# Will this change to a Trainium2 kernel pass its check?

The kernel runs 3 model parts in a row (w2v, aftf, olmo1) on the 8 cores of one Trainium2 chip. It is written with Tile and Bass and kept as a source tree under src/, which a build step joins into one file. The check builds it, runs it in the instruction-level simulator with the race detector on, and compares the outputs with a reference. The source before the change passes.

## The change

~~~diff
--- a/src/aftf/plan.py
+++ b/src/aftf/plan.py
@@ -6,7 +6,7 @@
     "wq2": (22 * KB, (128, 8, 128), BF16, 6, 10),
     "wk2": (24 * KB, (128, 8, 128), BF16, 6, 10),
     "wv2": (20 * KB, (128, 8, 128), BF16, 6, 10),
-    "wup2": (26 * KB, (128, 8, 512), BF16, 6, 14),
+    "wup2": (26 * KB, (128, 8, 512), BF16, 3, 14),
     "wdn2": (34 * KB, (128, 4, 1024), BF16, 6, 14),
     "wo2": (165 * KB, (128, 8, 1024), BF16, 9, 12),
     "x1_s": (123 * KB + 512, (128, 8, 64), BF16, 8, 10),
@@ -30,7 +30,7 @@
     "bo2": (199 * KB, (64, 1024), BF16, 5, 8),
     "bd2": (201 * KB, (64, 1024), BF16, 5, 15),
     "vec2": (197 * KB + 160, (128, 40), F32, 0, 15),
-    "rows2": (32 * KB + 256, (1, 4992), BF16, 0, 5),
+    "rows2": (34 * KB, (1, 4992), BF16, 0, 5),
     "stg2": (197 * KB + 512, (128, 3, 16), F32, 4, 15),
     "negmax": (198 * KB + 512, (128, 8), F32, 0, 10),
     "bkrow": (198 * KB + 128, (1, 128), BF16, 0, 10),
--- a/src/schedule.py
+++ b/src/schedule.py
@@ -31,14 +31,14 @@
     qkv.zeros(K)
     load_(K, "late_rows", load.late_rows(K) + aftf_load.rows(K))
     K.read_rank()
-    with exchange.round_of(K, 6, "h0_1", "mixA_d", "mixB_d", "hA_d", "pA_d0", "pA_d1"):
+    with exchange.round_of(K, 5, "h0_1", "mixA_d", "hA_d", "pA_d0", "pA_d1"):
         w2v_enter.rows_first(K)
         gather(K, "h0_1", "h0_s")
         both = attend.Attend(K, (w2v.A, w2v.B))
         rest = qkv.Rest(K, load.project(K) + load.kept(K) + load.up(K) + load.down(K) + load.after(K) + olmo1_load.vectors(K))
         attend.steps(K, both, 12, rest, head=lambda s: w2v_enter.tiles(K, s))
         scatter(K, "mixA_d", "mixA_s")
-        attend.steps(K, both, 3, rest, kept=attend.FLIPS, loads={0: olmo1_load.gate_up(K, "up00", "up01", "gate00"), 2: olmo1_load.gate_up(K, "gate01")})
+        attend.steps(K, both, 3, rest, kept=attend.FLIPS, loads={0: aftf_load.up(K) + olmo1_load.gate_up(K, "up00", "up01")})
         project.matmuls(K, A)
         project.statistics(K, A)
         aftf_load.columns(K)
@@ -51,23 +51,23 @@
         olmo1_load.cast(K)
         fold = olmo1_fold.Fold(K, 0)
         olmo1_fold.steps(K, fold)
-        mlp.run(K, A, range(4), range(4), dve=False, loads=aftf_load.positions(K) + aftf_load.early(K) + aftf_load.after(K) + aftf_load.up(K))
+        mlp.run(K, A, range(4), range(4), dve=False, loads=olmo1_load.gate_up(K, "gate00", "gate01") + aftf_load.early(K) + aftf_load.positions(K) + aftf_load.after(K))
         scatter(K, "pA_d0", "pA_s0")
         mlp.run(K, A, downs=range(4, 8), dve=False)
         pA = scatter(K, "pA_d1", "pA_s1", later=True)
-        attend.steps(K, both, 6)
-        near.weigh(K)
+        attend.steps(K, both, 6, rest)
         pA()
+    with exchange.round_of(K, 6, "mixB_d", "x1_d", "hB_d", "mix2_d", "h2_d0", "h2_d1"):
         scatter(K, "mixB_d", "mixB_s")
-    with exchange.round_of(K, 5, "x1_d", "hB_d", "mix2_d", "h2_d0", "h2_d1"):
         finish.run(K, A, ("stg2", 0), aftf_load.late(K)[:1])
-        near.flip(K)
         enter.run(K, a["yA"])
         project.columns(K, aftf_groups.ENTER)
         x1 = gather(K, "x1_d", "x1_s", later=True)
         enter.residual(K, a["yA"])
         project.matmuls(K, B)
+        near.weigh(K)
         project.statistics(K, B)
+        near.flip(K)
         project.norm(K, B)
         project.columns(K, B)
         x1()
@@ -88,12 +88,12 @@
         mlp.run(K, B, (3,), (0, 1), dve=False)
     with exchange.round_of(K, 7, "p2_0_d0", "p2_0_d1", "z3_d", "pB_d0", "pB_d1", "y0_root", "y1_root0"):
         stores.send_stripes(K, a["y0_root"], w2v.A.stripes, a["yA"])
-        mlp.run(K, C, range(4), range(4), loads=olmo1_load.gate_up(K, "gate10", "up10"))
+        mlp.run(K, C, range(4), range(4), loads=olmo1_load.gate_up(K, "gate10"))
         scatter(K, "p2_0_d0", "p2_0_s0")
         mlp.run(K, C, downs=range(4, 8))
         scatter(K, "p2_0_d1", "p2_0_s1")
         mlp.run(K, B, downs=(2, 3, 4))
-        finish.run(K, C, ("stg2", 2), olmo1_load.gate_up(K, "gate11"))
+        finish.run(K, C, ("stg2", 2), olmo1_load.gate_up(K, "up10", "gate11"))
         olmo1_enter.run(K, a["y2"])
         mlp.run(K, B, downs=(5, 6))
         olmo1_enter.columns(K)
@@ -101,31 +101,35 @@
         mlp.run(K, B, downs=(7,))
         mlp.run(K, D, range(4))
         tables.load(K, ACTF.Silu)
-        olmo1_fold.steps(K, olmo1_fold.Fold(K, 1))
+        fold = olmo1_fold.Fold(K, 1)
+        olmo1_fold.steps(K, fold, 9)
         z3()
         scatter(K, "pB_d0", "pB_s0")
         scatter(K, "pB_d1", "pB_s1")
         stores.send_rows(K, a["y1_root0"], a["y2"][0:32, :])
-        for q in range(2):
-            gateup.quarter(K, q, () if q else olmo1_load.down(K, "dn00", "dn01", "dn10", "dn11"))
+        gateup.quarter(K, 0, olmo1_load.down(K, "dn00", "dn01", "dn10", "dn11"))
+        olmo1_fold.steps(K, fold, 4)
+        gateup.quarter(K, 1)
+        olmo1_fold.steps(K, fold)
+        finish.run(K, B)
     names = ("p2_1_d0", "p2_1_d1", "p3_d0", "p3_d1", "y0_root", "y1_root1", "y2_root0", "y2_root1")
     with exchange.round_of(K, 8, *names):
-        for q in range(2, 4):
-            gateup.quarter(K, q)
+        stores.send_stripes(K, a["y0_root"], w2v.B.stripes, a["yB"])
+        gateup.quarter(K, 2)
+        gateup.quarter(K, 3)
         down.residual(K)
         stores.store(K, *stores.stripe_moves(K, a["y0_root"], w2v.A.stripes), (K.outs[1][0:256, :], a["y1_root0"][:, :]))
         mlp.run(K, D, downs=range(8))
         scatter(K, "p2_1_d0", "p2_1_s0")
         scatter(K, "p2_1_d1", "p2_1_s1")
-        finish.run(K, B)
-        stores.send_stripes(K, a["y0_root"], w2v.B.stripes, a["yB"])
+        stores.store(K, *stores.stripe_moves(K, a["y0_root"], w2v.B.stripes))
         for c in range(4):
             down.part(K, c)
             if c > 1:
                 scatter(K, f"p3_d{c - 2}", f"p3_s{c - 2}")
-        stores.store(K, *stores.stripe_moves(K, a["y0_root"], w2v.B.stripes))
-        finish.run(K, D)
-        stores.send_rows(K, a["y1_root1"], a["y2"][32:64, :])
+            if c == 2:
+                finish.run(K, D)
+                stores.send_rows(K, a["y1_root1"], a["y2"][32:64, :])
         down.total(K, 0)
         stores.send_rows(K, a["y2_root0"], a["y3_0"][:, :])
         down.total(K, 1)
--- a/src/w2v/qkv.py
+++ b/src/w2v/qkv.py
@@ -39,7 +39,7 @@
     return cols.rearrange("p (i two) -> p i two", two=2)[:, :, odd]
 class Rest:
     CHUNKS = {2: (2, 1), 3: (2, 1), 4: (2, 1), 5: (2, 1), 8: (1, 1), 9: (1, 0), 12: (0, 1), 13: (0, 1), 14: (0, 1)}
-    WARM = {0: 3, 1: 7, 6: 2, 7: 2}
+    WARM = {0: 3, 1: 7, 6: 2, 7: 2, 20: 3, 21: 3, 22: 3, 23: 2}
     NEEDS = (5, 10, 11, 15)
     def __init__(self, K, loads):
         self.K, self.h0, self.h1, self.marks, self.loads = K, K.A["h0_0"], K.A["h0_1"], [], loads
@@ -53,7 +53,7 @@
         if not place and i in self.NEEDS:
             s.pe.wait(*self.marks)
         if place == 2 and i in self.WARM:
-            bank = 7 if 5 < i < 12 else 5
+            bank = 7 if i > 5 else 5
             s.pe.wait(*self.free[bank])
             warm.matmuls(K, K.A.bank(bank), self.WARM[i])
             s.last(s.pe, K.A["ident"], K.A.pair[bank // 2])
~~~

## Review

The diff changes two placements in src/aftf/plan.py (wup2's start phase 6 to 3, rows2's offset to 34 KB). What are the fields of a plan entry, and which aftf tiles lie beside wup2 and rows2?

~~~text
$ cat -n src/aftf/plan.py | sed -n '1,60p'
1	from src.common.types import BF16, F32
2	KB = 1024
3	PLAN = {
4	    "pos": (42 * KB, (128, 4, 512), BF16, 6, 9),
5	    "nearT": (156 * KB + 256, (128, 1280), BF16, 8, 10),
6	    "wq2": (22 * KB, (128, 8, 128), BF16, 6, 10),
7	    "wk2": (24 * KB, (128, 8, 128), BF16, 6, 10),
8	    "wv2": (20 * KB, (128, 8, 128), BF16, 6, 10),
9	    "wup2": (26 * KB, (128, 8, 512), BF16, 6, 14),
10	    "wdn2": (34 * KB, (128, 4, 1024), BF16, 6, 14),
11	    "wo2": (165 * KB, (128, 8, 1024), BF16, 9, 12),
12	    "x1_s": (123 * KB + 512, (128, 8, 64), BF16, 8, 10),
13	    "x1_d": (135 * KB, (128, 8, 512), BF16, 7, 10),
14	    "heT": (62 * KB, (128, 512), BF16, 10, 10),
15	    "hvT": (63 * KB, (128, 512), BF16, 10, 10),
16	    "sig": (64 * KB, (128, 512), BF16, 10, 10),
17	    "heN": (65 * KB, (128, 4, 128), BF16, 10, 10),
18	    "hvN": (66 * KB, (128, 4, 128), BF16, 10, 10),
19	    "rden": (114 * KB, (128, 512), F32, 10, 10),
20	    "mix2_s": (119 * KB, (128, 8, 64), BF16, 10, 12),
21	    "mix2_d": (120 * KB, (128, 8, 64), BF16, 10, 12),
22	    "xC": (110 * KB, (64, 1024), F32, 8, 15),
23	    "zg2": (205 * KB, (64, 1024), BF16, 8, 15),
24	    **{f"h2_s{h}": (124 * KB + 512 + 512 * h, (128, 8, 32), BF16, 12, 14) for h in range(2)},
25	    **{f"h2_d{h}": ((127 + 4 * h) * KB, (128, 8, 256), BF16, 10, 14) for h in range(2)},
26	    **{f"hid2_{h}": ((155 + 2 * h) * KB, (128, 4, 256), BF16, 14, 14) for h in range(2)},
27	    **{f"p2_{h}_s{j}": ((165 + 8 * h + 2 * j) * KB, (128, 8, 128), BF16, 14, 15) for h in range(2) for j in range(2)},
28	    **{f"p2_{h}_d{j}": ((169 + 8 * h + 2 * j) * KB, (128, 8, 128), BF16, 13, 15) for h in range(2) for j in range(2)},
29	    "y2": (42 * KB, (64, 1024), BF16, 15, 17),
30	    "bo2": (199 * KB, (64, 1024), BF16, 5, 8),
31	    "bd2": (201 * KB, (64, 1024), BF16, 5, 15),
32	    "vec2": (197 * KB + 160, (128, 40), F32, 0, 15),
33	    "rows2": (32 * KB + 256, (1, 4992), BF16, 0, 5),
34	    "stg2": (197 * KB + 512, (128, 3, 16), F32, 4, 15),
35	    "negmax": (198 * KB + 512, (128, 8), F32, 0, 10),
36	    "bkrow": (198 * KB + 128, (1, 128), BF16, 0, 10),
37	}
~~~

The entries show offset, shape, type and two phase numbers: wup2 covers 26 to 34 KB, rows2 now 34 KB to 34816 + 9984 = 44800 bytes, with phases 0 to 5, and pos at 42 KB starts at 6. The diff's w2v names (w2v.A, w2v/qkv.py) lead to the w2v plan: which w2v tiles lie in 26 to 43.75 KB in phases 0 to 6?

~~~text
$ cat -n src/w2v/plan.py | sed -n '1,70p'
1	from src.common.types import BF16, F32
2	KB = 1024
3	PLAN = {
4	    **{f"xt{t}": ((46 + 2 * t) * KB, (128, 1024), BF16, 0, 0) for t in range(5)},
5	    "xe1": (56 * KB, (80, 1024), BF16, 0, 0),
6	    "sq": (147 * KB + 512, (128, 4, 1024), BF16, 0, 0),
7	    "h0_s": (58 * KB, (128, 8, 80), BF16, 0, 1),
8	    "h0_0": (0, (128, 8, 640), BF16, 0, 2),
9	    "h0_1": (10 * KB, (128, 8, 640), BF16, 0, 2),
10	    "wq1": (121 * KB, (128, 8, 128), BF16, 0, 2),
11	    "wk1": (123 * KB, (128, 8, 128), BF16, 0, 2),
12	    "wv1": (125 * KB, (128, 8, 128), BF16, 0, 2),
13	    "vT": (190 * KB, (128, 640), BF16, 1, 2),
14	    "qA": (135 * KB, (128, 512), BF16, 0, 6),
15	    "qB": (136 * KB, (128, 768), BF16, 0, 6),
16	    "kT0": (137 * KB + 512, (128, 1280), BF16, 0, 6),
17	    "kT1": (156 * KB + 256, (128, 1280), BF16, 0, 7),
18	    "v": (140 * KB, (128, 10, 128), BF16, 0, 6),
19	    "p0": (142 * KB + 512, (128, 640), BF16, 2, 6),
20	    "p1": (142 * KB + 1792, (128, 640), BF16, 2, 6),
21	    "p2": (142 * KB + 3072, (128, 640), BF16, 2, 6),
22	    "p3": (142 * KB + 4352, (128, 640), BF16, 2, 6),
23	    **{f"pT{i}": ((181 * KB, 147 * KB + 512)[i // 2] + 4480 * (i % 2), (128, 5, 448), BF16, 2, 6) for i in range(4)},
24	    "wo1": (70 * KB, (128, 8, 1024), BF16, 0, 7),
25	    "wup1": (86 * KB, (128, 8, 512), BF16, 0, 9),
26	    "wdn1": (94 * KB, (128, 4, 1024), BF16, 0, 11),
27	    "xA": (102 * KB, (64, 1024), F32, 0, 8),
28	    "xB": (106 * KB, (96, 1024), F32, 0, 13),
29	    "xAb": (110 * KB, (64, 1024), BF16, 0, 5),
30	    "xBb": (195 * KB, (96, 1024), BF16, 0, 9),
31	    "mixA_s": (114 * KB, (128, 8, 64), BF16, 2, 4),
32	    "mixA_d": (115 * KB, (128, 8, 64), BF16, 0, 4),
33	    "mixB_s": (116 * KB, (128, 8, 96), BF16, 3, 7),
34	    "mixB_d": (117 * KB + 512, (128, 8, 96), BF16, 0, 7),
35	    "hA_s": (121 * KB, (128, 8, 64), BF16, 4, 6),
36	    "hB_s": (122 * KB, (128, 8, 96), BF16, 7, 9),
37	    "hA_d": (127 * KB, (128, 8, 512), BF16, 0, 6),
38	    "hB_d": (143 * KB, (128, 8, 768), BF16, 7, 9),
39	    "hidA": (159 * KB, (128, 4, 512), BF16, 6, 6),
40	    "hidB": (159 * KB, (128, 4, 768), BF16, 9, 11),
41	    **{f"pA_s{h}": (165 * KB + 4096 * h, (128, 8, 256), BF16, 6, 8) for h in range(2)},
42	    **{f"pA_d{h}": (173 * KB + 4096 * h, (128, 8, 256), BF16, 0, 8) for h in range(2)},
43	    **{f"pB_s{h}": (181 * KB + 6144 * h, (128, 8, 384), BF16, 11, 13) for h in range(2)},
44	    **{f"pB_d{h}": (143 * KB + 6144 * h, (128, 8, 384), BF16, 11, 13) for h in range(2)},
45	    "yA": (193 * KB, (64, 1024), BF16, 8, 10),
46	    "yB": (195 * KB, (96, 1024), BF16, 13, 14),
47	    "rows0": (22 * KB, (1, 2304), BF16, 0, 0),
48	    "rows1": (27 * KB, (1, 2688), BF16, 0, 1),
49	    "vec0": (198 * KB + 576, (128, 18), F32, 0, 2),
50	    "vec1": (197 * KB, (128, 40), F32, 0, 13),
51	    "bo1": (66 * KB, (1, 1024), BF16, 0, 7),
52	    "bd1": (68 * KB, (96, 1024), BF16, 0, 13),
53	    "st1": (62 * KB + 512, (128, 6, 16), F32, 0, 1),
54	    "stg1": (197 * KB + 768, (128, 2, 16), F32, 4, 13),
55	    "att1": (63 * KB, (128, 22, 4), F32, 2, 6),
56	    "zg": (64 * KB, (96, 1024), BF16, 4, 7),
57	}
~~~

With the diff, the aftf plan has wup2 at 26 to 34 KB and rows2 at 34 to 43.75 KB. The loads gate00, gate01, up00, up01 and gate10, up10 in the diff belong to olmo1: which of its tiles lie in these bytes, and in which phases do the weight slots start and end?

~~~text
$ cat -n src/olmo1/plan.py | sed -n '1,60p'
1	from src.common.types import BF16, F32
2	KB = 1024
3	AT = {"gate00": 0, "gate01": 8, "up00": 46, "up01": 54, "gate10": 16, "gate11": 86, "up10": 8, "up11": 54}
4	SPAN = {"gate00": (3, 15), "up00": (3, 15), "gate01": (3, 6), "up01": (3, 6), "gate10": (13, 16), "up10": (8, 16), "gate11": (13, 16), "up11": (8, 16)}
5	DOWN = {"dn00": (70, 13), "dn01": (78, 13), "dn10": (165, 16), "dn11": (26, 16)}
6	PLAN = {
7	    **{n: (o * KB, (128, 8, 512), BF16, *SPAN[n]) for n, o in AT.items()},
8	    **{n: (o * KB, (128, 2, 2048), BF16, since, 17) for n, (o, since) in DOWN.items()},
9	    **{f"ft0{i}": ((16 + i) * KB, (128, 512), BF16, 6, 12) for i in range(3)},
10	    **{f"ft1{i}": ((102 + i) * KB, (128, 512), BF16, 9, 16) for i in range(3)},
11	    "z3_s": (67 * KB, (128, 8, 32), BF16, 15, 16),
12	    "z3_d": (135 * KB, (128, 8, 256), BF16, 11, 16),
13	    **{f"hid3_s{q}": ((62 + q) * KB, (128, 2, 256), BF16, 16, 17) for q in range(4)},
14	    "sg0": (193 * KB, (128, 256), F32, 16, 16),
15	    "sg1": (194 * KB, (128, 256), F32, 16, 16),
16	    "y1T": (66 * KB, (128, 256), BF16, 15, 17),
17	    "p3_s0": (102 * KB, (128, 8, 384), BF16, 17, 17),
18	    "p3_s1": (114 * KB, (128, 8, 128), BF16, 17, 17),
19	    "p3_d0": (127 * KB, (128, 8, 384), BF16, 16, 17),
20	    "p3_d1": (133 * KB, (128, 8, 128), BF16, 16, 17),
21	    "y3T0": (67 * KB, (128, 384), BF16, 17, 17),
22	    "y3T1": (66 * KB + 512, (128, 128), BF16, 17, 17),
23	    "y3_0": (121 * KB, (32, 1536), BF16, 17, 17),
24	    "y3_1": (124 * KB, (32, 512), BF16, 17, 17),
25	    "vec3": (197 * KB + 320, (128, 16), F32, 0, 15),
26	    "vec3_b": (197 * KB + 384, (128, 16), BF16, 0, 5),
27	}
~~~

The printed plans put no w2v tile of phases 2 to 6 in 26 to 43.75 KB. rows1 fills 27 to 32.25 KB in phases 0 to 1 and rows2 lies clear of it; gate01 ends at 6. The diff moves gate00 and gate01 behind olmo1_fold.steps and splits Fold(K, 1): which tiles does Fold read and write, and how are steps counted?

~~~text
$ cat -n src/olmo1/fold.py | sed -n '1,60p'
1	from src.common.section import section
2	from src.common.types import ALU
3	class Fold:
4	    def __init__(self, K, c):
5	        self.K, self.c, self.i, self.scaled, self.added = K, c, 0, [], []
6	        self.todo = [(w, k) for w in ("up", "gate") for k in range(8)]
7	    def into(self, s):
8	        self.s = s
9	    def step(self):
10	        if self.i < len(self.todo):
11	            self.scaled.append(self.scale(*self.todo[self.i]))
12	        if 0 < self.i <= len(self.todo):
13	            self.add(*self.todo[self.i - 1])
14	        self.i += 1
15	    def scale(self, w, k):
16	        s, a, nc = self.s, self.K.A, self.K.nc
17	        high, g, t = a[f"{w}{self.c}1"], a["vec3"], a[f"ft{self.c}{self.i % 3}"]
18	        s.last(s.dve, high, g, t)
19	        s.dve.wait(*self.added[-2:-1])
20	        return s.dve.tick(nc.vector.tensor_scalar(out=t[:, :], in0=high[:, k, :], scalar1=g[:, 8 + k : 9 + k], scalar2=None, op0=ALU.mult))
21	    def add(self, w, k):
22	        s, a, nc = self.s, self.K.A, self.K.nc
23	        low, g, t = a[f"{w}{self.c}0"], a["vec3"], a[f"ft{self.c}{(self.i - 1) % 3}"]
24	        s.dve.wait(self.scaled[self.i - 1])
25	        s.last(s.dve, low, g, t)
26	        w_, gain = low[:, k, :], g[:, k : k + 1]
27	        step = nc.vector.scalar_tensor_tensor(out=w_, in0=w_, scalar=gain, in1=t[:, :], op0=ALU.mult, op1=ALU.add)
28	        self.added.append(s.dve.tick(step))
29	def steps(K, fold, n=None):
30	    left = len(fold.todo) + 1 - fold.i
31	    n = left if n is None else min(n, left)
32	    if not n:
33	        return
34	    with section(K, f"fold{fold.c}{fold.i}") as s:
35	        fold.into(s)
36	        for _ in range(n):
37	            fold.step()
~~~

The diff changes src/schedule.py throughout: what lies between the hunks (late rows, casts, mlp runs)?

~~~text
$ cat -n src/schedule.py | sed -n '1,80p'
1	from src.aftf import enter, mix, near
2	from src.aftf import groups as aftf_groups
3	from src.aftf import load as aftf_load
4	from src.aftf import plan as aftf_plan
5	from src.common import arena, consts, exchange, finish, mlp, project, stores, tables
6	from src.common.context import Kernel
7	from src.common.types import ACTF
8	from src.olmo1 import down, gateup
9	from src.olmo1 import enter as olmo1_enter
10	from src.olmo1 import fold as olmo1_fold
11	from src.olmo1 import load as olmo1_load
12	from src.olmo1 import plan as olmo1_plan
13	from src.w2v import attend, load, qkv
14	from src.w2v import enter as w2v_enter
15	from src.w2v import config as w2v
16	from src.w2v import plan as w2v_plan
17	from src.w2v.groups import GROUP
18	PLAN = {**consts.PLAN, **w2v_plan.PLAN, **aftf_plan.PLAN, **olmo1_plan.PLAN}
19	def run(tc, ins, outs):
20	    nc = tc.nc
21	    with nc.sbuf_tensor("arena", [128, arena.SIZE // 4], arena.F32) as slab:
22	        K = Kernel(tc, ins, outs, arena.Arena(nc, slab, PLAN))
23	        with tc.manual_schedule():
24	            stages(K)
25	def stages(K):
26	    a, load_ = K.A, K.stream.issue
27	    A, B, (C, D), P = GROUP["A"], GROUP["B"], aftf_groups.STRIPES, aftf_groups.PROJECT
28	    load_(K, "first", load.first(K))
29	    load.entered(K)
30	    consts.make(K)
31	    qkv.zeros(K)
32	    load_(K, "late_rows", load.late_rows(K) + aftf_load.rows(K))
33	    K.read_rank()
34	    with exchange.round_of(K, 6, "h0_1", "mixA_d", "mixB_d", "hA_d", "pA_d0", "pA_d1"):
35	        w2v_enter.rows_first(K)
36	        gather(K, "h0_1", "h0_s")
37	        both = attend.Attend(K, (w2v.A, w2v.B))
38	        rest = qkv.Rest(K, load.project(K) + load.kept(K) + load.up(K) + load.down(K) + load.after(K) + olmo1_load.vectors(K))
39	        attend.steps(K, both, 12, rest, head=lambda s: w2v_enter.tiles(K, s))
40	        scatter(K, "mixA_d", "mixA_s")
41	        attend.steps(K, both, 3, rest, kept=attend.FLIPS, loads={0: olmo1_load.gate_up(K, "up00", "up01", "gate00"), 2: olmo1_load.gate_up(K, "gate01")})
42	        project.matmuls(K, A)
43	        project.statistics(K, A)
44	        aftf_load.columns(K)
45	        project.norm(K, A)
46	        project.columns(K, A)
47	        gather(K, "hA_d", "hA_s")
48	        attend.steps(K, both, 5, rest)
49	        project.bias(K, A)
50	        tables.load(K, ACTF.Gelu_apprx_tanh)
51	        olmo1_load.cast(K)
52	        fold = olmo1_fold.Fold(K, 0)
53	        olmo1_fold.steps(K, fold)
54	        mlp.run(K, A, range(4), range(4), dve=False, loads=aftf_load.positions(K) + aftf_load.early(K) + aftf_load.after(K) + aftf_load.up(K))
55	        scatter(K, "pA_d0", "pA_s0")
56	        mlp.run(K, A, downs=range(4, 8), dve=False)
57	        pA = scatter(K, "pA_d1", "pA_s1", later=True)
58	        attend.steps(K, both, 6)
59	        near.weigh(K)
60	        pA()
61	        scatter(K, "mixB_d", "mixB_s")
62	    with exchange.round_of(K, 5, "x1_d", "hB_d", "mix2_d", "h2_d0", "h2_d1"):
63	        finish.run(K, A, ("stg2", 0), aftf_load.late(K)[:1])
64	        near.flip(K)
65	        enter.run(K, a["yA"])
66	        project.columns(K, aftf_groups.ENTER)
67	        x1 = gather(K, "x1_d", "x1_s", later=True)
68	        enter.residual(K, a["yA"])
69	        project.matmuls(K, B)
70	        project.statistics(K, B)
71	        project.norm(K, B)
72	        project.columns(K, B)
73	        x1()
74	        gather(K, "hB_d", "hB_s")
75	        project.bias(K, B)
76	        mix.run(K, aftf_load.late(K)[1:])
77	        scatter(K, "mix2_d", "mix2_s")
78	        tables.load(K, ACTF.Gelu_apprx_tanh)
79	        mlp.run(K, B, (0, 1))
80	        project.matmuls(K, P, aftf_load.down(K) + olmo1_load.gate_up(K, "up11"))
~~~

Fold.todo holds eight up blocks and then eight gate blocks. steps without n runs all; schedule.py lines 52-54 run it before the mlp.run that now issues gate00 and gate01, so scale and add touch both gate tiles beforehand. Does the arena hand out an unwritten tile, refuse it, or release the earlier owner, as h0_0 and h0_1 under 0 to 20 KB?

~~~text
$ cat -n src/common/arena.py | sed -n '1,80p'
1	from src.common.types import BF16, F32
2	SIZE = 207 * 1024
3	PAIRS = 4
4	ROOT = {"y0_root": [1280, 1024], "y1_root0": [256, 1024], "y1_root1": [256, 1024], "y2_root0": [256, 1536], "y2_root1": [256, 512]}
5	def width(shape, dtype):
6	    n = 4 if dtype == F32 else 2
7	    for d in shape[1:]:
8	        n *= d
9	    return n
10	def check(plan):
11	    rows = [(o, o + width(s, t), a, b, n) for n, (o, s, t, a, b) in plan.items()]
12	    for i, (lo, hi, a, b, n) in enumerate(rows):
13	        assert hi <= SIZE and lo % 32 == 0, f"{n} ends at {hi}"
14	        for lo2, hi2, a2, b2, n2 in rows[:i]:
15	            assert hi <= lo2 or hi2 <= lo or b < a2 or b2 < a, f"{n} and {n2} share bytes in stages {max(a, a2)}..{min(b, b2)}"
16	class Arena:
17	    def __init__(self, nc, slab, plan):
18	        check(plan)
19	        base = nc.lookup_mloc(slab).addr
20	        self.t = {n: nc.alloc_sbuf_tensor_at(n, list(s), t, offset=base + o) for n, (o, s, t, _, _) in plan.items()}
21	        for name, shape in ROOT.items():
22	            self.t[name] = nc.dram_tensor(name, shape, BF16)
23	        self.pair = [nc.alloc_psum_tensor(f"pair{i}", [128, 2, 512], F32) for i in range(PAIRS)]
24	    def __getitem__(self, name):
25	        return self.t[name]
26	    def bank(self, i):
27	        return self.pair[i // 2][:, i % 2, :]
28	    def half(self, i):
29	        return self.pair[i // 2][:, i % 2, :].bitcast(BF16)
~~~

Where is gate_up, the loader named in the diff, defined and called over the whole of src/, and does any other place load gate00 or gate01 or fold them?

~~~text
$ grep -rnE 'gate_up|gate0|"gate|gate\{|olmo1_fold|Fold\(|def last|def issue|def section' src
src/olmo1/gateup.py:7:    with section(K, f"gateup{q}") as s:
src/olmo1/gateup.py:10:            for i, w in enumerate(("gate", "up")):
src/olmo1/plan.py:3:AT = {"gate00": 0, "gate01": 8, "up00": 46, "up01": 54, "gate10": 16, "gate11": 86, "up10": 8, "up11": 54}
src/olmo1/plan.py:4:SPAN = {"gate00": (3, 15), "up00": (3, 15), "gate01": (3, 6), "up01": (3, 6), "gate10": (13, 16), "up10": (8, 16), "gate11": (13, 16), "up11": (8, 16)}
src/olmo1/fold.py:6:        self.todo = [(w, k) for w in ("up", "gate") for k in range(8)]
src/olmo1/load.py:6:def gate_up(K, *names):
src/schedule.py:10:from src.olmo1 import fold as olmo1_fold
src/schedule.py:41:        attend.steps(K, both, 3, rest, kept=attend.FLIPS, loads={0: olmo1_load.gate_up(K, "up00", "up01", "gate00"), 2: olmo1_load.gate_up(K, "gate01")})
src/schedule.py:52:        fold = olmo1_fold.Fold(K, 0)
src/schedule.py:53:        olmo1_fold.steps(K, fold)
src/schedule.py:80:        project.matmuls(K, P, aftf_load.down(K) + olmo1_load.gate_up(K, "up11"))
src/schedule.py:91:        mlp.run(K, C, range(4), range(4), loads=olmo1_load.gate_up(K, "gate10", "up10"))
src/schedule.py:96:        finish.run(K, C, ("stg2", 2), olmo1_load.gate_up(K, "gate11"))
src/schedule.py:104:        olmo1_fold.steps(K, olmo1_fold.Fold(K, 1))
src/common/section.py:25:    def last(self, clock, *tensors):
src/common/section.py:35:def section(K, name):
src/common/stream.py:18:    def issue(self, K, name, loads):
~~~

The function check in src/common/arena.py looks at the plan alone: the end and alignment of each tile, and overlaps in bytes and stages; Arena.__getitem__ returns a tile without asking whether it was written. Each gate0 tile is loaded only by the gate_up call that the diff moves. How does gate_up build its loads, and what does cast supply to Fold?

~~~text
$ cat -n src/olmo1/load.py | sed -n '1,50p'
1	def vectors(K):
2	    t = K.A["vec3_b"]
3	    return [(t, t[:, :].rearrange("p (h k) -> p h k", h=2), K.ins["olmo1_g_m"][:].rearrange("(h p k) -> p h k", h=2, k=8))]
4	def cast(K):
5	    K.nc.gpsimd.tensor_copy(K.A["vec3"][:, :], K.A["vec3_b"][:, :])
6	def gate_up(K, *names):
7	    loads = []
8	    for n in names:
9	        c, h, src = int(n[-2]), int(n[-1]), K.ins["olmo1_w_" + n[:-2]]
10	        rows = src[1024 * h : 1024 * h + 1024, 512 * c : 512 * c + 512]
11	        loads.append((K.A[n], K.A[n][:, :, :], rows.rearrange("(p k) n -> p k n", k=8)))
12	    return loads
13	def down(K, *names):
14	    loads = []
15	    for n in names:
16	        c, j = int(n[-2]), int(n[-1])
17	        rows = K.ins["olmo1_w_down"][512 * c : 512 * c + 512, :].rearrange("(p j) n -> p j n", j=4)
18	        for half in (slice(0, 1024), slice(1024, 2048)):
19	            loads.append((K.A[n], K.A[n][:, :, half], rows[:, 2 * j : 2 * j + 2, half]))
20	    return loads
~~~

src/ names gate_up at line 6 of src/olmo1/load.py and last at line 25 of src/common/section.py. What does last wait for?

~~~text
$ cat -n src/common/section.py | sed -n '1,60p'
1	from contextlib import contextmanager
2	ENGINES = ("tensor", "scalar", "vector", "gpsimd")
3	def whole(t):
4	    return t[tuple(slice(None) for _ in t.shape)]
5	class Clock:
6	    def __init__(self, section, engine, sem):
7	        self.section, self.engine, self.sem, self.n, self.seen = section, engine, sem, 0, {}
8	    def tick(self, step):
9	        step.then_inc(self.sem, 1)
10	        self.n += 1
11	        return self, self.n
12	    def wait(self, *marks):
13	        for clock, n in marks:
14	            if clock.section is self.section and self.seen.get(clock, 0) < n:
15	                self.seen[clock] = n
16	                self.engine.wait_ge(clock.sem, n)
17	class Section:
18	    def __init__(self, nc, sems, done):
19	        self.done, self.at_end, self.loads = done, {}, {}
20	        self.sp = Clock(self, nc.sync, None)
21	        self.clocks = [Clock(self, getattr(nc, e), sem) for e, sem in zip(ENGINES, sems)]
22	        self.pe, self.act, self.dve, self.pool = self.clocks
23	    def free(self, mark, *tensors):
24	        self.done.setdefault((mark[0].sem, mark[1]), []).extend(map(whole, tensors))
25	    def last(self, clock, *tensors):
26	        for t in tensors:
27	            self.at_end[clock, t.name] = t
28	    def close(self):
29	        for (clock, _), t in self.at_end.items():
30	            self.free((clock, clock.n), t)
31	        for c in self.clocks:
32	            if c.n:
33	                self.done.setdefault((c.sem, c.n), [])
34	@contextmanager
35	def section(K, name):
36	    done = {}
37	    with K.nc.named_scope(name), K.tc.tile_critical(name=name, done=done):
38	        s = Section(K.nc, K.sems, done)
39	        yield s
40	        s.close()
~~~

The grep found a function issue at line 18 of src/common/stream.py, and schedule.py line 26 takes K.stream.issue as load_. How are loads queued, and does a load given to a later mlp.run reach its queue before the earlier fold?

~~~text
$ cat -n src/common/stream.py | sed -n '1,60p'
1	from src.common.section import section, whole
2	RING = 8
3	class Stream:
4	    def __init__(self, tc):
5	        self.ring = [tc.alloc_semaphore(f"load{i}") for i in range(RING)]
6	        self.turn = 0
7	    def put(self, K, s, loads, *marks):
8	        s.sp.wait(*marks)
9	        for tensor, dst, src, *slow in loads:
10	            sem = self.ring[self.turn % RING]
11	            n = s.loads.get(sem.num, 0)
12	            if self.turn >= RING:
13	                K.nc.sync.wait_ge(sem, n)
14	            s.loads[sem.num] = n + 16
15	            K.nc.sync.dma_start(out=dst, in_=src, allow_slow_non_contiguous=bool(slow)).then_inc(sem, 16)
16	            s.done.setdefault((sem, n + 16), []).append(whole(tensor))
17	            self.turn += 1
18	    def issue(self, K, name, loads):
19	        with section(K, "load_" + name) as s:
20	            self.put(K, s, loads)
21	def folded(K, name, src, k=8):
22	    t = K.A[name]
23	    return t, whole(t), K.ins[src][:, :].rearrange("(p k) n -> p k n", k=k)
24	def blocked(K, name, src):
25	    t = K.A[name]
26	    return t, whole(t), K.ins[src][:, :].rearrange("(k p) n -> p k n", p=128)
~~~

The grep found a section name at line 7 and a loop over "gate" and "up" at line 10 of src/olmo1/gateup.py, and the diff places quarters 0 and 1 between parts of Fold(K, 1). Which gate and up tiles does each quarter read?

~~~text
$ cat -n src/olmo1/gateup.py | sed -n '1,45p'
1	from src.common.section import section
2	from src.common.types import ACTF, ALU
3	def quarter(K, q, loads=()):
4	    nc, a = K.nc, K.A
5	    z, hid = a["z3_d"], a[f"hid3_s{q}"]
6	    half = q // 2
7	    with section(K, f"gateup{q}") as s:
8	        for j in range(2):
9	            ps, sg = a.pair[j], a[f"sg{j}"]
10	            for i, w in enumerate(("gate", "up")):
11	                for c in range(8):
12	                    piece = a[f"{w}{half}0"]
13	                    lhsT = piece[:, c, :].rearrange("p (m j) -> p m j", j=4)[:, :, 2 * (q % 2) + j]
14	                    s.last(s.pe, piece)
15	                    step = nc.tensor.matmul(ps[:, i, 0:256], lhsT=lhsT, rhs=z[:, :, 32 * c : 32 * c + 32], start=c == 0, stop=c == 7)
16	                full = s.pe.tick(step)
17	                if s.pe.n == 1:
18	                    K.stream.put(K, s, loads, full)
19	                if i == 0:
20	                    s.act.wait(full)
21	                    ready = s.act.tick(nc.scalar.activation(out=sg[:, :], in_=ps[:, 0, 0:256], func=ACTF.Silu))
22	            s.dve.wait(full, ready)
23	            done = s.dve.tick(nc.vector.tensor_tensor(out=hid[:, j, :], in0=sg[:, :], in1=ps[:, 1, 0:256], op=ALU.mult))
24	            s.free(done, a.pair[j], sg)
25	        s.last(s.pe, z)
26	        s.last(s.dve, hid)
~~~

Each quarter reads gate and up of half q//2 with final 0, so quarters 0 and 1 do not touch Fold(K, 1)'s tiles. Section.last only records release marks, and put issues DMAs inside the section that calls it. How does the simulator treat a read of a tensor whose load is not yet issued?

~~~text
$ grep -rnE '[Uu]ninitiali[sz]ed|unwritten|before (it is |being )?written|never written|stale (read|data)|read.before.write' lib/concourse
(library or docs, not printed)
~~~

The stub bass_interp_rust.pyi, near line 462, says that reads of unwritten bytes or of another tensor's bytes raise unless the check is switched off. Not opened: near.weigh and near.flip, the banks of the new WARM steps, the round membership of mixB_d, and src/common/consts.py. Does the fold of gate01 at phase 6 stop the kernel with such a read?

## Verdict

1. The change drops gate00 and gate01 from the loads of schedule.py line 41 and gives them to mlp.run at line 54. The grep over src/ shows no other load of them.
2. Fold(K, 0) stands at lines 52-53. fold.py line 6 lists eight up and eight gate blocks; steps without n runs them all. scale (line 17) reads gate01 and add (lines 23-27) reads and rewrites gate00. Formerly the loads preceded the fold.
3. Now the fold precedes the loads. Arena.__getitem__ checks nothing, and section.last records only release marks. gate00 and gate01 cover 0 to 16 KB, the bytes of h0_0 and h0_1 (w2v/plan.py lines 8-9). The simulator's stub says that, with its check left on (the default), reading bytes last written through another tensor raises. This risk weighs most and should fire at the first gate scale. Without that check the later load would leave gate00 unfolded: wrong values.
4. wup2 (26-34 KB from stage 3) and rows2 (34816 to 44800 bytes, stages 0-5) meet no tile of the three printed plans; consts.PLAN was not read.
5. Splitting Fold(K, 1) is closed: gateup.py line 12 reads gate00 and up00 in quarters 0 and 1.
6. Still open are, among the parts not read, the bank 7 waits of WARM steps 20-23, near.weigh's and near.flip's moves, and mixB_d's change of round. Each is weighed as less likely to decide than step 3.

Forecast: bad read.

## The check

~~~text
tile_stack_w2v_aftf_olmo1.py: 39 modules, 1467 lines
E   concourse.bass_interp.WorkerFailure: Worker process crashed during simulation: 1 (exit code 1), 2 (exit code 1), 3 (exit code 1), 4 (exit code 1), 5 (exit code 1), 6 (exit code 1), 7 (exit code 1), 8 (exit code 1)
E   Worker 1 raised RuntimeError: Attempt to read data for sbuf tensor timed_kernel/gate01_206 (id: 119) accessed memory that's potentially conflicting with
E     - timed_kernel/h0_0_107 (debug: Some(OpDebugInfo(OpDebugInfoData { op_name: None, tensorizer_id: None, filename: Some("tile_stack_w2v_aftf_olmo1.py"), lineno: Some(423), bass_funcname: Some("common_arena__Arena.__init__"), kernel_name: Some("test_tile_stack_w2v_aftf_olmo1:timed_kernel"), 
E    [len(self.mem_ids) = 154]
E   caused by RuntimeError: in instruction I-1363: OpDebugInfo(OpDebugInfoData { op_name: None, tensorizer_id: None, filename: Some("tile_stack_w2v_aftf_olmo1.py"), lineno: Some(791), bass_funcname: Some("olmo1_fold__Fold.scale"), kernel_name: Some("test_tile_stack_w2v_aftf_olmo1:timed_kernel/fold00"), 
E   (The other workers' errors are in this exception's `raised`, and on stderr.)
1 failed
~~~

## Finding the cause

The run answered that worker 1 stopped in Fold.scale, section fold00, reading gate01 over h0_0's bytes. A patch must fold the gate blocks after their loads. Which places of the changed schedule, from the fold on, could take the remaining steps?

~~~text
$ cat -n src/schedule.py | sed -n '34,105p'
34	    with exchange.round_of(K, 5, "h0_1", "mixA_d", "hA_d", "pA_d0", "pA_d1"):
35	        w2v_enter.rows_first(K)
36	        gather(K, "h0_1", "h0_s")
37	        both = attend.Attend(K, (w2v.A, w2v.B))
38	        rest = qkv.Rest(K, load.project(K) + load.kept(K) + load.up(K) + load.down(K) + load.after(K) + olmo1_load.vectors(K))
39	        attend.steps(K, both, 12, rest, head=lambda s: w2v_enter.tiles(K, s))
40	        scatter(K, "mixA_d", "mixA_s")
41	        attend.steps(K, both, 3, rest, kept=attend.FLIPS, loads={0: aftf_load.up(K) + olmo1_load.gate_up(K, "up00", "up01")})
42	        project.matmuls(K, A)
43	        project.statistics(K, A)
44	        aftf_load.columns(K)
45	        project.norm(K, A)
46	        project.columns(K, A)
47	        gather(K, "hA_d", "hA_s")
48	        attend.steps(K, both, 5, rest)
49	        project.bias(K, A)
50	        tables.load(K, ACTF.Gelu_apprx_tanh)
51	        olmo1_load.cast(K)
52	        fold = olmo1_fold.Fold(K, 0)
53	        olmo1_fold.steps(K, fold)
54	        mlp.run(K, A, range(4), range(4), dve=False, loads=olmo1_load.gate_up(K, "gate00", "gate01") + aftf_load.early(K) + aftf_load.positions(K) + aftf_load.after(K))
55	        scatter(K, "pA_d0", "pA_s0")
56	        mlp.run(K, A, downs=range(4, 8), dve=False)
57	        pA = scatter(K, "pA_d1", "pA_s1", later=True)
58	        attend.steps(K, both, 6, rest)
59	        pA()
60	    with exchange.round_of(K, 6, "mixB_d", "x1_d", "hB_d", "mix2_d", "h2_d0", "h2_d1"):
61	        scatter(K, "mixB_d", "mixB_s")
62	        finish.run(K, A, ("stg2", 0), aftf_load.late(K)[:1])
63	        enter.run(K, a["yA"])
64	        project.columns(K, aftf_groups.ENTER)
65	        x1 = gather(K, "x1_d", "x1_s", later=True)
66	        enter.residual(K, a["yA"])
67	        project.matmuls(K, B)
68	        near.weigh(K)
69	        project.statistics(K, B)
70	        near.flip(K)
71	        project.norm(K, B)
72	        project.columns(K, B)
73	        x1()
74	        gather(K, "hB_d", "hB_s")
75	        project.bias(K, B)
76	        mix.run(K, aftf_load.late(K)[1:])
77	        scatter(K, "mix2_d", "mix2_s")
78	        tables.load(K, ACTF.Gelu_apprx_tanh)
79	        mlp.run(K, B, (0, 1))
80	        project.matmuls(K, P, aftf_load.down(K) + olmo1_load.gate_up(K, "up11"))
81	        project.statistics(K, P)
82	        project.norm(K, P)
83	        mlp.run(K, B, (2,))
84	        for p in (C, D):
85	            project.columns(K, p)
86	            gather(K, p.hd, p.h)
87	        project.bias(K, P)
88	        mlp.run(K, B, (3,), (0, 1), dve=False)
89	    with exchange.round_of(K, 7, "p2_0_d0", "p2_0_d1", "z3_d", "pB_d0", "pB_d1", "y0_root", "y1_root0"):
90	        stores.send_stripes(K, a["y0_root"], w2v.A.stripes, a["yA"])
91	        mlp.run(K, C, range(4), range(4), loads=olmo1_load.gate_up(K, "gate10"))
92	        scatter(K, "p2_0_d0", "p2_0_s0")
93	        mlp.run(K, C, downs=range(4, 8))
94	        scatter(K, "p2_0_d1", "p2_0_s1")
95	        mlp.run(K, B, downs=(2, 3, 4))
96	        finish.run(K, C, ("stg2", 2), olmo1_load.gate_up(K, "up10", "gate11"))
97	        olmo1_enter.run(K, a["y2"])
98	        mlp.run(K, B, downs=(5, 6))
99	        olmo1_enter.columns(K)
100	        z3 = gather(K, "z3_d", "z3_s", later=True)
101	        mlp.run(K, B, downs=(7,))
102	        mlp.run(K, D, range(4))
103	        tables.load(K, ACTF.Silu)
104	        fold = olmo1_fold.Fold(K, 1)
105	        olmo1_fold.steps(K, fold, 9)
~~~

The run showed the gate01 read before its load. Fold writes to ft0 and reads vec3, both by name; the diff also moves the gate loads into mlp.run. Which engines does mlp.run's up use?

~~~text
$ grep -rnE . src/common/mlp.py
1:from src.common.section import section
2:from src.common.types import ACTF
3:def chunks(T):
4:    n = 8 if 8 * T <= 512 else 4
5:    return [(r, n) for r in range(0, 8, n)]
6:class Banks:
7:    def __init__(self, K, s):
8:        self.K, self.s, self.i, self.emptied = K, s, 0, []
9:    def take(self, n):
10:        self.s.pe.wait(*self.emptied[-2:-1] if self.i > 1 else ())
11:        self.i += 1
12:        return self.K.A.bank(6 + (self.i - 1) % 2)[:, 0:n]
13:    def give(self, mark):
14:        self.emptied.append(mark)
15:        return mark
16:def up(K, s, p, banks, tiles):
17:    nc, a, T = K.nc, K.A, p.T
18:    h, w, hid = a[p.hd], a[p.wup], a[p.hid]
19:    for j in tiles:
20:        for r0, nr in chunks(T):
21:            ps = banks.take(nr * T)
22:            for k in range(8):
23:                cols = h[:, r0 : r0 + nr, T * k : T * k + T]
24:                mm = nc.tensor.matmul(ps, lhsT=w[:, k, 128 * j : 128 * j + 128], rhs=cols, start=k == 0, stop=k == 7)
25:            s.act.wait(s.pe.tick(mm))
26:            b, out = a[p.vec][:, p.bup + j : p.bup + j + 1], hid[:, j, r0 * T : r0 * T + nr * T]
27:            s.last(s.pe, h, w)
28:            s.last(s.act, hid, a[p.vec], a.pair[3])
29:            banks.give(s.act.tick(nc.scalar.activation(out=out, in_=ps, func=ACTF.Gelu_apprx_tanh, bias=b)))
30:            yield
31:def down(K, s, p, banks, tiles, dve=True):
32:    nc, a, T = K.nc, K.A, p.T
33:    w, hid = a[p.wdn], a[p.hid]
34:    ready = banks.emptied[-1:]
35:    s.pe.wait(*banks.emptied[-2 * len(chunks(T)) : -len(chunks(T))])
36:    for j in tiles:
37:        for r0, nr in chunks(T):
38:            ps = banks.take(nr * T)
39:            for k in range(4):
40:                s.pe.wait(*ready if k == 3 else ())
(56 lines in all)
~~~

The changed schedule shows attend.steps and then pA() behind the mlp.run call that is given the gate loads and the mlp.run call after it. mlp.py's printed lines show up on the PE and ACT, but lines 41 to 56, where loads are issued and dve is used, were not shown. Do eight up steps before the loads, with the rest after attend.steps, cure the read?

The message names gate01 read over bytes of h0_0 by Fold.scale in section fold00. fold.py line 6 puts eight up blocks before eight gate blocks, and steps without a number runs all of them. schedule.py line 53 does so, while the changed line 41 loads just aftf's wup2, up00 and up01, and line 54 issues gate00 and gate01 after the fold. Moving these two names from line 41 to line 54 while leaving line 53 unlimited set it off. The patch folds the eight up scalings first. The rest, including the last up addition, runs behind the gate loads and attend.steps, before pA(). Clock.wait drops Fold's marks of an earlier section, so the ft0 tile between the parts is likely ordered by Tile through section.last.

~~~diff
--- a/src/schedule.py
+++ b/src/schedule.py
@@ -50,12 +50,13 @@
         tables.load(K, ACTF.Gelu_apprx_tanh)
         olmo1_load.cast(K)
         fold = olmo1_fold.Fold(K, 0)
-        olmo1_fold.steps(K, fold)
+        olmo1_fold.steps(K, fold, 8)
         mlp.run(K, A, range(4), range(4), dve=False, loads=olmo1_load.gate_up(K, "gate00", "gate01") + aftf_load.early(K) + aftf_load.positions(K) + aftf_load.after(K))
         scatter(K, "pA_d0", "pA_s0")
         mlp.run(K, A, downs=range(4, 8), dve=False)
         pA = scatter(K, "pA_d1", "pA_s1", later=True)
         attend.steps(K, both, 6, rest)
+        olmo1_fold.steps(K, fold)
         pA()
     with exchange.round_of(K, 6, "mixB_d", "x1_d", "hB_d", "mix2_d", "h2_d0", "h2_d1"):
         scatter(K, "mixB_d", "mixB_s")
~~~

The fold of gate01 and gate00 should find loaded weights and the conflicting read of gate01 should be gone. The whole check likely passes; parts left unread, such as the bank waits of the new WARM steps and the moved near calls, could still show a second fault.

~~~text
tile_stack_w2v_aftf_olmo1.py: 39 modules, 1468 lines
Relative error of output 0 in the simulator: 3.680e-03
Relative error of output 1 in the simulator: 4.888e-03
Relative error of output 2 in the simulator: 5.939e-03
1 passed
~~~

The fix was run again with one part left out at a time (lines of the changed kernel):
- src/schedule.py:53: needed; without it: E   concourse.bass_interp.WorkerFailure: Worker process crashed during simulation: 1 (exit code 1), 2 (exit code 1), 3 (exit code 1), 4 (exit code 1), 5 (exit code 1), 6 (exit code 1), 7 (exit code 1)
- src/schedule.py:59: needed; without it: E   AssertionError: relative error 1.672163e-01 > 2e-2 in output 2

## Why

The change moved gate00 and gate01 from the loads at line 41 of src/schedule.py to the mlp.run at line 54, but left olmo1_fold.steps(K, fold) at line 53 without a number. Fold.todo holds eight up blocks, then eight gate blocks, so that call took in the gate blocks before their loads were issued. The check stopped in Fold.scale, section fold00: the read of gate01 conflicted with h0_0, with which it shares bytes. Limiting line 53 to eight steps and running the rest at line 59, behind attend.steps, passed. With the line 53 edit left out workers crashed again; with line 59 left out, output 2 missed its tolerance, at 1.672163e-01.

In these runs the gate half of Fold(K, 0) failed when it stood before the loads of gate00 and gate01, and held when it stood behind them.

Read before the verdict: src/aftf/plan.py:1-60, src/w2v/plan.py:1-70, src/olmo1/plan.py:1-60, src/olmo1/fold.py:1-60, src/schedule.py:1-80, src/common/arena.py:1-80, src/olmo1/load.py:1-50, src/common/section.py:1-60, src/common/stream.py:1-60, src/olmo1/gateup.py:1-45.
